# Will this change to a Trainium2 kernel pass its check?

The kernel runs 3 model parts in a row (gptneo, yuan, nllbd) on the 8 cores of one Trainium2 chip. It is written with Tile and Bass and kept as a source tree under src/, which a build step joins into one file. The check builds it, runs it in the instruction-level simulator with the race detector on, and compares the outputs with a reference. The source before the change passes.

## The change

~~~diff
--- a/src/nllbd/plan.py
+++ b/src/nllbd/plan.py
@@ -47,5 +47,5 @@
     PLAN[f"bias_{b}"] = ([P, COLUMNS[b] // P], FP32, "act", 30 * KB + 320 + i * 128)
 PLAN["mean_a"] = ([P, COLUMNS["a"]], BF16, "keys", 62 * KB)
 PLAN["mean_c"] = ([P, COLUMNS["c"]], BF16, "keys", 63 * KB + 512)
-PLAN["mean_m"] = ([P, COLUMNS["m"]], BF16, "act", 36 * KB + 320)
+PLAN["mean_m"] = ([P, COLUMNS["m"]], BF16, "act", 24 * KB + 512)
 
--- a/src/nllbd/weights.py
+++ b/src/nllbd/weights.py
@@ -11,20 +11,20 @@
         table.spread(raw[:, i, :], f"nllbd_b_{name}", skip_group_check=True)
     env.nc.scalar.copy(out=out[:], in_=raw[:])
     return {"a": out[:, 0, :], "c": out[:, 1, :], "m": out[:, 2, :]}
-def load(env, place, tiles, *names):
+def load(env, place, tiles, *names, run=None):
     whole = lambda t: t[:]
     sources = {
         "w_a": [(lambda t, n=n: t[:, :, n * HE : (n + 1) * HE], rows(env, w)) for n, w in enumerate(("w_q", "w_k", "w_v"))],
         "wo": [(whole, env.ins["nllbd_w_o"][:, :])],
-        "mem": [(whole, env.ins["nllbd_mem"].rearrange("(i p) d -> p i d", i=SB))],
+        "mem": [(lambda t, i=i: t[:, i, :], env.ins["nllbd_mem"][i * P : (i + 1) * P, :]) for i in range(SB)],
         "wck": [(whole, memory_rows(env, "w_ck"))],
         "wcv": [(whole, memory_rows(env, "w_cv"))],
         "w_c": [(whole, rows(env, "w_cq"))],
         "wco": [(whole, env.ins["nllbd_w_co"][:, :])],
         "w_m": [(whole, rows(env, "w_up"))],
-        "down": [(whole, env.ins["nllbd_w_down"].rearrange("(c p) d -> p c d", c=KU))],
+        "down": [(lambda t, c=c: t[:, c, :], env.ins["nllbd_w_down"][c * P : (c + 1) * P, :]) for c in range(KU)],
     }
     for name in names:
         tiles[name] = place(name)
-        env.stream.load(tiles[name], *((cut(tiles[name]), src) for cut, src in sources[name]))
+        env.stream.load(tiles[name], *((cut(tiles[name]), src) for cut, src in sources[name]), run=None if name == "w_m" else run)
 
--- a/src/schedule.py
+++ b/src/schedule.py
@@ -111,7 +111,7 @@
     mean, bias = fold("a", mid)
     mine = yuan("own")
     yuan_hand.settle(env, got, own, mine, 0)
-    gath = yuan_hand.announce(env, yuan, got, own, mine)
+    gath = yuan_gath = yuan_hand.announce(env, yuan, got, own, mine)
     center.subtract(env, mid, mean)
     env.warm.spin(18)
     raw = attend.banks(env, "a", P)
@@ -121,7 +121,7 @@
     late = yuan_hand.scatter(env, yuan, part, 1)
     base = hand.base(env, nllbd, mine[:, 0, :], output_bias["a"], "a")
     env.stream.hold(arrived)
-    weights.load(env, nllbd, tiles, "mem", "wck", "wcv", "w_c", "wco")
+    weights.load(env, nllbd, tiles, "mem", "wck", "wcv", "w_c", "wco", run=512)
     held = project.scaled(env, nllbd, out, small, "a")
     qT = attend.turn(env, nllbd, "qT_a", held[:, 0, :], bias[:, 0:1], 5, "dve")
     kT = attend.turn(env, nllbd, "kT_a", held[:, 1, :], bias[:, 1:2], 6, "act")
@@ -131,7 +131,6 @@
     mixT = attend.mixed(env, nllbd, p, [held[:, 2, :]], bias[:, 2:3], "a")
     part = hand.project(env, nllbd, "a", lambda n: [(mixT[:], tiles["wo"][:, n * 512 : (n + 1) * 512])])
     got = hand.scatter(env, nllbd, part, "a")
-    first = yuan_hand.output(env, yuan, gath)
     memT = nllbd("memT")
     for i in range(SB):
         memory.turn(env, nllbd, tiles, i, memT)
@@ -144,7 +143,7 @@
     small, arrived = project.scale(env, nllbd, gath, "c")
     base = hand.base(env, nllbd, x[:], output_bias["c"], "c")
     env.stream.hold(arrived)
-    weights.load(env, nllbd, tiles, "w_m", "down")
+    weights.load(env, nllbd, tiles, "w_m", "down", run=512)
     held = project.scaled(env, nllbd, out, small, "c")
     qT = attend.turn(env, nllbd, "qT_c", held[:, 0, :], bias[:, 0:1], 4, "dve")
     raw = attend.banks(env, "c", SB * P)
@@ -156,7 +155,7 @@
     got = hand.scatter(env, nllbd, part, "c")
     mid = center.gains(env, nllbd, second, tiles, "m")
     mean = center.means(env, nllbd, mid, "m")
-    env.warm.spin(12)
+    env.warm.spin(6)
     x, gath = hand.settle(env, nllbd, got, base, "c")
     bias = center.biases(env, nllbd, second, tiles, "m")
     center.subtract(env, mid, mean)
@@ -166,6 +165,7 @@
     small, arrived = project.scale(env, nllbd, gath, "m")
     base = hand.base(env, nllbd, x[:], output_bias["m"], "m")
     rest = yuan_hand.gather_rest(env, yuan, mine)
+    first = yuan_hand.output(env, yuan, yuan_gath)
     neo_hand.store(env, whole)
     held = project.scaled(env, nllbd, out, small, "m")
     hidT = hidden.turn(env, nllbd, held, bias)
~~~

## Review

The change moves mean_m, splits loads with run=512, moves yuan_hand.output after gather_rest, and shortens a spin. Which files does src/ hold, so that the placement plan, the stream loader and the hand module can be opened?

~~~text
$ wc -l src/*
    1 src/NAME
  206 src/build.py
   44 src/common/arena.py
   23 src/common/consts.py
   15 src/common/env.py
   23 src/common/evac.py
   16 src/common/exchange.py
   14 src/common/handoff.py
   10 src/common/kinds.py
   20 src/common/norms.py
    4 src/common/order.py
   10 src/common/softmax.py
   32 src/common/stream.py
   43 src/common/vectors.py
   13 src/common/warm.py
   16 src/gptneo/config.py
   14 src/gptneo/down.py
   49 src/gptneo/hand.py
   29 src/gptneo/norm.py
   26 src/gptneo/plan.py
   13 src/gptneo/up.py
   17 src/gptneo/weights.py
    8 src/main.py
   48 src/nllbd/attend.py
   32 src/nllbd/center.py
   18 src/nllbd/config.py
   42 src/nllbd/hand.py
   14 src/nllbd/hidden.py
   24 src/nllbd/memory.py
   50 src/nllbd/plan.py
   16 src/nllbd/prepare.py
   22 src/nllbd/project.py
   29 src/nllbd/weights.py
  176 src/schedule.py
   29 src/yuan/config.py
   46 src/yuan/hand.py
   12 src/yuan/keys.py
   38 src/yuan/plan.py
   29 src/yuan/project.py
   34 src/yuan/rope.py
   14 src/yuan/scores.py
   42 src/yuan/soft.py
   20 src/yuan/values.py
   25 src/yuan/weights.py
 1406 total
~~~

The listing shows the plans, src/common/stream.py and src/yuan/hand.py among the files. Which code orders the waits and queues of the stream loads, and what does its run argument mean?

~~~text
$ cat -n src/common/stream.py | sed -n '1,32p'
1	from src.common.order import wait_for
2	RING = 12
3	class Stream:
4	    def __init__(self, env):
5	        self.env = env
6	        self.sems = [env.tc.alloc_semaphore(f"stream{i}") for i in range(RING)]
7	        self.loads, self.gate = 0, None
8	    def load(self, tile, *pieces, run=None):
9	        self.together([(tile, pieces)], run=run)
10	        return tile
11	    def hold(self, instruction):
12	        self.gate = instruction
13	    def together(self, loads, side=None, run=None):
14	        tc, nc = self.env.tc, self.env.nc
15	        small = list(side[1]) if side else []
16	        share = -(-len(small) // len(loads))
17	        done, queue = {}, []
18	        for tile, pieces in [*loads, *([side] if side else [])]:
19	            sem = self.sems[self.loads % RING]
20	            self.loads += 1
21	            done[(sem, 16 * len(pieces))] = [tile]
22	            queue.append((sem, pieces))
23	        with tc.tile_critical(name=f"stream{self.loads}", done=done):
24	            if self.gate is not None:
25	                wait_for(tc, tc.active_crit_inst, self.gate, "the stream leaves the DMA engines to the exchange")
26	                self.gate = None
27	            for sem, pieces in queue[: len(loads)]:
28	                for out, src in pieces:
29	                    nc.sync.dma_start(out=out, in_=src, max_dma_last_dim=run).then_inc(sem, 16)
30	                for out, src in small[:share]:
31	                    nc.sync.dma_start(out=out, in_=src).then_inc(queue[-1][0], 16)
32	                small = small[share:]
~~~

The listing gave src/nllbd/plan.py fifty lines. Which bytes of region act does mean_m get before and after the change, and which other tiles are placed there?

~~~text
$ cat -n src/nllbd/plan.py | sed -n '1,50p'
1	from src.common.arena import KB
2	from src.common.kinds import BF16, CORES, FP32, P
3	from src.nllbd.config import COLUMNS, D, HE, KD, KU, SB, SOURCE, UNITS
4	PLAN = {
5	    "w_a": ([P, KD, 3 * HE], BF16, "keys", 0),
6	    "wo": ([P, D], BF16, "keys", 6 * KB),
7	    "w_c": ([P, KD, HE], BF16, "keys", 8 * KB),
8	    "wco": ([P, D], BF16, "keys", 10 * KB),
9	    "wck": ([P, KD, HE], BF16, "keys", 12 * KB),
10	    "wcv": ([P, KD, HE], BF16, "keys", 14 * KB),
11	    "w_m": ([P, KD, UNITS], BF16, "keys", 16 * KB),
12	    "down": ([P, KU, D], BF16, "keys", 24 * KB),
13	    "mem": ([P, SB, D], BF16, "keys", 32 * KB),
14	    "memT": ([P, KD, SOURCE], BF16, "keys", 38 * KB),
15	    "kcT": ([P, SOURCE], BF16, "keys", 44 * KB),
16	    "vc": ([P, SB, HE], BF16, "keys", 44 * KB + 768),
17	    "mid_a": ([P, KD, 3 * HE], BF16, "keys", 46 * KB),
18	    "mid_c": ([P, KD, HE], BF16, "keys", 52 * KB),
19	    "mid_m": ([P, KD, UNITS], BF16, "keys", 54 * KB),
20	    "res": ([P, 3, P], FP32, "vectors", 2 * KB),
21	    "proj_a": ([P, 3, HE], BF16, "act", 0),
22	    "proj_c": ([P, 1, HE], BF16, "act", 768),
23	    "proj_m": ([P, KU, P], BF16, "act", 1 * KB),
24	    "qT_a": ([P, P], BF16, "act", 2 * KB),
25	    "kT_a": ([P, P], BF16, "act", 2 * KB + 256),
26	    "qT_c": ([P, P], BF16, "act", 2 * KB + 512),
27	    "p_a": ([P, 2, P], BF16, "act", 4 * KB),
28	    "p_c": ([P, 2, SOURCE], BF16, "act", 4 * KB + 512),
29	    "pT_a": ([P, 2, P], BF16, "act", 6 * KB),
30	    "pT_c": ([P, 2 * SB, P], BF16, "act", 6 * KB + 512),
31	    "mixT_a": ([P, P], BF16, "act", 8 * KB),
32	    "mixT_c": ([P, P], BF16, "act", 8 * KB + 256),
33	    "hidT": ([P, KU, P], BF16, "act", 9 * KB),
34	    "last": ([P, P], BF16, "act", 10 * KB),
35	    "every": ([P, CORES, P], BF16, "qkv", 20 * KB),
36	}
37	for i, b in enumerate("acm"):
38	    at = i * 6656
39	    PLAN[f"part_{b}"] = ([P, CORES, P], BF16, "qkv", at)
40	    PLAN[f"got_{b}"] = ([P, CORES, P], BF16, "qkv", at + 2048)
41	    PLAN[f"gath_{b}"] = ([P, CORES, 70], FP32, "qkv", at + 4096)
42	    PLAN[f"msg_{b}"] = ([P, 70], FP32, "qkv", at + 6336)
43	    PLAN[f"x_{b}"] = ([P, P], FP32, "act", 26 * KB + 512 + i * 1024)
44	    PLAN[f"base_{b}"] = ([P, P], FP32, "act", 27 * KB + i * 1024)
45	    PLAN[f"base16_{b}"] = ([P, P], BF16, "act", 29 * KB + 512 + i * 256)
46	    PLAN[f"small_{b}"] = ([P, 16], FP32, "act", 30 * KB + 256 + i * 128)
47	    PLAN[f"bias_{b}"] = ([P, COLUMNS[b] // P], FP32, "act", 30 * KB + 320 + i * 128)
48	PLAN["mean_a"] = ([P, COLUMNS["a"]], BF16, "keys", 62 * KB)
49	PLAN["mean_c"] = ([P, COLUMNS["c"]], BF16, "keys", 63 * KB + 512)
50	PLAN["mean_m"] = ([P, COLUMNS["m"]], BF16, "act", 36 * KB + 320)
~~~

The listing gave src/schedule.py 176 lines. In what order do the stages around the changed lines stand, from line 97 to the end?

~~~text
$ cat -n src/schedule.py | sed -n '97,176p'
97	    for g in range(PIECES):
98	        values.piece(env, mix, vals[g], pz, g)
99	        if g == 0:
100	            values.new_position(env, mix, v_new, diag)
101	        if g == PIECES // 2:
102	            whole = neo_hand.output(env, neo, gath)
103	        if g >= PIECES - 4:
104	            env.warm.spin(2)
105	    mixT = values.finish(env, yuan, mix)
106	    part = yuan_hand.project(env, yuan, mixT, wo, 0)
107	    got = yuan_hand.scatter(env, yuan, part, 0)
108	    mid = center.gains(env, nllbd, second, tiles, "a")
109	    part = yuan_hand.project(env, yuan, mixT, wo, 1)
110	    fold = lambda block, mid: (center.means(env, nllbd, mid, block), center.biases(env, nllbd, second, tiles, block))
111	    mean, bias = fold("a", mid)
112	    mine = yuan("own")
113	    yuan_hand.settle(env, got, own, mine, 0)
114	    gath = yuan_hand.announce(env, yuan, got, own, mine)
115	    center.subtract(env, mid, mean)
116	    env.warm.spin(18)
117	    raw = attend.banks(env, "a", P)
118	    attend.masks(env, raw, env.consts.mask[:])
119	    out = project.product(env, gath, mid, "a", (0, 1, 4))
120	    small, arrived = project.scale(env, nllbd, gath, "a")
121	    late = yuan_hand.scatter(env, yuan, part, 1)
122	    base = hand.base(env, nllbd, mine[:, 0, :], output_bias["a"], "a")
123	    env.stream.hold(arrived)
124	    weights.load(env, nllbd, tiles, "mem", "wck", "wcv", "w_c", "wco")
125	    held = project.scaled(env, nllbd, out, small, "a")
126	    qT = attend.turn(env, nllbd, "qT_a", held[:, 0, :], bias[:, 0:1], 5, "dve")
127	    kT = attend.turn(env, nllbd, "kT_a", held[:, 1, :], bias[:, 1:2], 6, "act")
128	    attend.scores(env, raw, qT, kT, masked=True)
129	    p = attend.soft(env, nllbd, raw, small, "a")
130	    env.warm.spin(8)
131	    mixT = attend.mixed(env, nllbd, p, [held[:, 2, :]], bias[:, 2:3], "a")
132	    part = hand.project(env, nllbd, "a", lambda n: [(mixT[:], tiles["wo"][:, n * 512 : (n + 1) * 512])])
133	    got = hand.scatter(env, nllbd, part, "a")
134	    first = yuan_hand.output(env, yuan, gath)
135	    memT = nllbd("memT")
136	    for i in range(SB):
137	        memory.turn(env, nllbd, tiles, i, memT)
138	    mid = center.gains(env, nllbd, second, tiles, "c")
139	    x, gath = hand.settle(env, nllbd, got, base, "a")
140	    mean, bias = fold("c", mid)
141	    center.subtract(env, mid, mean)
142	    kcT = memory.keys(env, nllbd, tiles, memT, second.col("nllbd_b_ck"))
143	    out = project.product(env, gath, mid, "c", (0,))
144	    small, arrived = project.scale(env, nllbd, gath, "c")
145	    base = hand.base(env, nllbd, x[:], output_bias["c"], "c")
146	    env.stream.hold(arrived)
147	    weights.load(env, nllbd, tiles, "w_m", "down")
148	    held = project.scaled(env, nllbd, out, small, "c")
149	    qT = attend.turn(env, nllbd, "qT_c", held[:, 0, :], bias[:, 0:1], 4, "dve")
150	    raw = attend.banks(env, "c", SB * P)
151	    attend.scores(env, raw, qT, kcT)
152	    p = attend.soft(env, nllbd, raw, small, "c")
153	    vc = memory.values(env, nllbd, tiles, memT)
154	    mixT = attend.mixed(env, nllbd, p, [vc[:, i, :] for i in range(SB)], second.col("nllbd_b_cv"), "c")
155	    part = hand.project(env, nllbd, "c", lambda n: [(mixT[:], tiles["wco"][:, n * 512 : (n + 1) * 512])])
156	    got = hand.scatter(env, nllbd, part, "c")
157	    mid = center.gains(env, nllbd, second, tiles, "m")
158	    mean = center.means(env, nllbd, mid, "m")
159	    env.warm.spin(12)
160	    x, gath = hand.settle(env, nllbd, got, base, "c")
161	    bias = center.biases(env, nllbd, second, tiles, "m")
162	    center.subtract(env, mid, mean)
163	    yuan_hand.settle(env, late, own, mine, 1)
164	    env.warm.spin(10)
165	    out = project.product(env, gath, mid, "m", (0, 1))
166	    small, arrived = project.scale(env, nllbd, gath, "m")
167	    base = hand.base(env, nllbd, x[:], output_bias["m"], "m")
168	    rest = yuan_hand.gather_rest(env, yuan, mine)
169	    neo_hand.store(env, whole)
170	    held = project.scaled(env, nllbd, out, small, "m")
171	    hidT = hidden.turn(env, nllbd, held, bias)
172	    part = hand.project(env, nllbd, "m", lambda n: [(hidT[:, c, :], tiles["down"][:, c, n * 512 : (n + 1) * 512]) for c in range(4)])
173	    yuan_hand.store(env, first, rest)
174	    got = hand.scatter(env, nllbd, part, "m")
175	    env.warm.spin(24)
176	    hand.finish(env, nllbd, got, base)
~~~

The listing gave src/yuan/hand.py 46 lines. What do announce, output and gather_rest read and write?

~~~text
$ cat -n src/yuan/hand.py | sed -n '1,46p'
1	from src.common import evac
2	from src.common.handoff import columns_sum, rows_sum, stream_block
3	from src.common.kinds import BF16, CORES, P
4	from src.common.norms import block_stats
5	from src.yuan.config import HEADS
6	def project(env, place, mixT, wo, half):
7	    nc = env.nc
8	    part = place(f"part{half}")
9	    for n in range(2):
10	        y = env.arena.bank(f"yuan_y{half}{n}", n, [P, 4, P])
11	        for h in range(HEADS):
12	            at = (half * 2 + n) * 512
13	            nc.tensor.matmul(y[:], lhsT=mixT[:, h, :], rhs=wo[:, h, at : at + 512], start=h == 0, stop=h == HEADS - 1)
14	        evac.copy(nc, "act" if n else "dve", part[:, n * 4 : (n + 1) * 4, :], y[:])
15	    return part
16	def scatter(env, place, part, half):
17	    got = place(f"got{half}")
18	    env.exchange.scatter(got[:], part[:])
19	    return got
20	def settle(env, got, residual, own, half):
21	    total = env.arena.bank(f"yuan_total{half}", 2, [P, P])
22	    rows_sum(env, total[:], got, [(env.consts.eye[:], residual[:, half, :])])
23	    evac.copy(env.nc, "dve", own[:, half, :], total[:])
24	def announce(env, place, got, residual, own):
25	    msg, gath = place("msg"), place("gath")
26	    block_stats(env.nc, msg[:, 64:70], own[:, 0, :])
27	    turned = env.arena.bank("yuan_own_turned", 3, [P, P])
28	    columns_sum(env, turned[:], got, [(residual[:, 0, :], env.consts.eye[:])])
29	    evac.copy(env.nc, "act", msg[:, 0:64].bitcast(BF16), turned[:])
30	    env.exchange.gather(gath[:], msg[:])
31	    return gath
32	def gather_rest(env, place, own):
33	    rest = place("rest")
34	    env.exchange.gather(rest[:], own[:, 1, :])
35	    return rest
36	def output(env, place, gath):
37	    out = place("first")
38	    turned = env.arena.bank("yuan_out", 7, [P, CORES, P], BF16)
39	    for r in range(CORES):
40	        env.nc.tensor.transpose(turned[:, r, :], stream_block(gath, r), env.consts.eye[:])
41	    evac.copy(env.nc, "act", out[:], turned[:])
42	    return out
43	def store(env, first, rest):
44	    dst = env.outs[1].rearrange("t (h r n) -> t h r n", h=2, n=P)
45	    env.nc.sync.dma_start(out=dst[:, 0], in_=first[:])
46	    env.nc.sync.dma_start(out=dst[:, 1], in_=rest[:])
~~~

The plan of nllbd showed an offset placement per tile. Open hazards: mean_m sharing bytes in act, gath and first living later, PSUM bank 7 for yuan_out, stream counts with more pieces and run, and engine order. Which bytes does src/yuan/plan.py give gath, first, rest and own?

~~~text
$ cat -n src/yuan/plan.py | sed -n '1,38p'
1	from src.common.arena import KB
2	from src.common.kinds import BF16, CORES, FP32, P
3	from src.yuan.config import BLOCKS, E, HE, HEADS, KD, KEY_PIECES, PAST, PIECE, PIECES, POSITIONS, QKV_PIECE, QUADS, RUN, STAGES
4	PLAN = {
5	    "cos": ([P, 64], FP32, "const", 2368),
6	    "sin": ([P, 64], FP32, "const", 2624),
7	    "nsin": ([P, 64], FP32, "const", 2880),
8	    "wo": ([P, HEADS, 2048], BF16, "wo", 0),
9	    "rot_a": ([P, 4, E], FP32, "act", 0),
10	    "rot_b": ([P, 4, E], FP32, "act", 2 * KB),
11	    "qk": ([P, 4, E], BF16, "act", 4 * KB),
12	    "v_new": ([P, HEADS, E], BF16, "act", 5 * KB),
13	    "qT": ([P, P, HEADS], BF16, "act", 5 * KB + 512),
14	    "scores": ([P, HEADS, P], FP32, "act", 6 * KB),
15	    "p": ([P, HEADS, PAST], BF16, "act", 7 * KB),
16	    "pz": ([P, QUADS, RUN, BLOCKS], BF16, "act", 8 * KB + 512),
17	    "diag": ([P, HEADS, P], BF16, "act", 10 * KB + 512),
18	    "mixT": ([P, HEADS, P], BF16, "act", 11 * KB),
19	    "small": ([P, 32], FP32, "act", 11 * KB + 512),
20	    "scratch": ([P, E], FP32, "act", 2 * KB),
21	    "part0": ([P, CORES, P], BF16, "act", 12 * KB),
22	    "part1": ([P, CORES, P], BF16, "act", 14 * KB),
23	    "got0": ([P, CORES, P], BF16, "act", 16 * KB),
24	    "got1": ([P, CORES, P], BF16, "act", 18 * KB),
25	    "first": ([P, CORES, P], BF16, "act", 20 * KB),
26	    "rest": ([P, CORES, P], BF16, "act", 22 * KB),
27	    "own": ([P, 2, P], BF16, "act", 35 * KB + 512),
28	    "msg": ([P, 70], FP32, "act", 36 * KB),
29	    "gath": ([P, CORES, 70], FP32, "act", 36 * KB + 320),
30	}
31	for i in range(KD // QKV_PIECE):
32	    PLAN[f"qkv{i}"] = ([P, QKV_PIECE, 3, HE], BF16, "qkv", i * QKV_PIECE * 3 * HE * 2)
33	for h in range(HEADS):
34	    PLAN[f"keys{h}"] = ([P, P, PAST], BF16, "keys", h * 32 * KB)
35	for g in range(KEY_PIECES):
36	    PLAN[f"stage{g}"] = ([P, POSITIONS, E], BF16, "big", 32 * KB + g % STAGES * 4 * KB)
37	for g in range(PIECES):
38	    PLAN[f"vals{g}"] = ([P, PIECE, RUN, E], BF16, "big", g * 4 * KB)
~~~

The listing gave src/gptneo/plan.py 26 lines. Which bytes of act and qkv does it give its tiles, in particular those stored late by neo_hand.store?

~~~text
$ cat -n src/gptneo/plan.py | sed -n '1,26p'
1	from src.common.arena import KB
2	from src.common.kinds import BF16, CORES, FP32, P
3	from src.gptneo.config import D, KD, KU, OWN, UNITS, UP_PIECE
4	PLAN = {
5	    "x": ([P, D], BF16, "act", 0),
6	    "xn": ([P, D], BF16, "act", 4 * KB),
7	    "hT": ([P, KD, P], BF16, "act", 8 * KB),
8	    "hidT": ([P, KU, P], BF16, "act", 12 * KB),
9	    "part": ([P, CORES, OWN], BF16, "act", 14 * KB),
10	    "got": ([P, CORES, OWN], BF16, "act", 18 * KB),
11	    "xown": ([P, 2, P], BF16, "act", 22 * KB),
12	    "pick": ([P, 2], BF16, "act", 22 * KB + 512),
13	    "own": ([P, 2, P], BF16, "act", 24 * KB),
14	    "square": ([P, OWN], FP32, "act", 24 * KB + 512),
15	    "msg": ([P, 129], FP32, "act", 25 * KB + 512),
16	    "gath": ([P, CORES, 129], FP32, "act", 26 * KB + 512),
17	    "whole": ([P, 2, CORES, P], BF16, "act", 30 * KB + 640),
18	    "stats": ([P, 4, 6], FP32, "act", 34 * KB + 640),
19	    "mv": ([P, 2], FP32, "act", 34 * KB + 736),
20	    "rstd": ([P, 1], FP32, "act", 34 * KB + 768),
21	    "shift": ([P, 1], FP32, "act", 34 * KB + 800),
22	}
23	for k in range(KD // UP_PIECE):
24	    PLAN[f"up{k}"] = ([P, UP_PIECE, UNITS], BF16, "big", 32 * KB + k * UP_PIECE * UNITS * 2)
25	for c in range(KU):
26	    PLAN[f"down{c}"] = ([P, D], BF16, "big", c * D * 2)
~~~

The plan of nllbd showed sizes in symbols. Which values do COLUMNS, SB, KU, KD, HE and UNITS have in src/nllbd/config.py?

~~~text
$ cat -n src/nllbd/config.py | sed -n '1,18p'
1	from src.common.kinds import CORES, P
2	D = 1024
3	KD = D // P
4	HEADS = 16 // CORES
5	E = 64
6	HE = HEADS * E
7	SOURCE = 384
8	SB = SOURCE // P
9	UNITS = 4096 // CORES
10	KU = UNITS // P
11	EPS = 1e-5
12	SCALE = 0.125
13	C8 = ("core_a", "core_b", "hbm")
14	SHARDS = {f"nllbd_{w}": (None, C8) for w in ("w_q", "w_k", "w_v", "w_cq", "w_ck", "w_cv", "w_up")}
15	SHARDS |= {f"nllbd_{w}": (C8, None) for w in ("w_o", "w_co", "w_down")}
16	SHARDS |= {f"nllbd_{b}": (C8,) for b in ("b_q", "b_k", "b_v", "b_o", "b_cq", "b_ck", "b_cv", "b_co", "b_up", "b_down")}
17	COLUMNS = {"a": 3 * HE, "c": HE, "m": UNITS}
18	BIASES = {"a": ("b_q", "b_k", "b_v"), "c": ("b_cq",), "m": ("b_up",)}
~~~

The hand read showed yuan_out in bank 7. Which PSUM banks do the tiles of src/ take, so that holders of bank 7 between the old and new places of yuan_out can be named?

~~~text
$ grep -rnE 'bank\(|bank =' src
src/gptneo/down.py:6:    banks = [env.arena.bank(f"neo_y{n}", 2 + n, [P, 4, P]) for n in range(4)]
src/gptneo/norm.py:20:        turned = env.arena.bank(f"neo_turned{i}", 6 + i, [P, 8, P], BF16)
src/gptneo/hand.py:24:    total = env.arena.bank("neo_total", 0, [P, HALVES, P])
src/gptneo/hand.py:25:    turned = env.arena.bank("neo_own_turned", 1, [P, HALVES, P])
src/gptneo/hand.py:43:        turned = env.arena.bank(f"neo_out{h}", 6 + h, [P, CORES, P], BF16)
src/gptneo/up.py:5:    banks = [env.arena.bank(f"neo_pre{i}", i, [P, 4, P], FP32) for i in range(2)]
src/gptneo/up.py:8:            bank = banks[c // 4]
src/nllbd/hand.py:14:        y = env.arena.bank(f"nllbd_y_{block}{n}", n, [P, 4, P])
src/nllbd/hand.py:27:    total = env.arena.bank(f"nllbd_total_{block}", 2, [P, P])
src/nllbd/hand.py:31:    turned = env.arena.bank(f"nllbd_own_{block}", 3, [P, P])
src/nllbd/hand.py:38:    total = env.arena.bank("nllbd_total_m", 2, [P, P])
src/nllbd/project.py:11:    outs = [env.arena.bank(f"nllbd_proj_{block}{i}", bank, [P, n]) for i, bank in enumerate(banks)]
src/nllbd/memory.py:5:    turned = env.arena.bank(f"nllbd_mem{i}", 6 + i % 2, [P, KD, P], BF16)
src/nllbd/memory.py:11:    raw = env.arena.bank("nllbd_kc", 6, [HE, SOURCE])
src/nllbd/memory.py:18:    raw = env.arena.bank("nllbd_vc", 7, [P, SB, HE])
src/nllbd/weights.py:9:    raw = env.arena.bank("nllbd_res", 5, [P, 3, P])
src/nllbd/prepare.py:14:    banks = [env.arena.bank(f"nllbd_lift_{block}{i}", 6 + i, [P, n]) for i in range(2)]
src/nllbd/attend.py:6:    turned = env.arena.bank(f"nllbd_{name}_turned", bank, [P, P], BF16)
src/nllbd/attend.py:12:    return env.arena.bank(f"nllbd_scores_{block}", 2, [P, HEADS, 512])[:, :, :n]
src/nllbd/attend.py:36:    mix = env.arena.bank(f"nllbd_mix_{block}", 5, [HE, P])
src/nllbd/attend.py:38:        turned = env.arena.bank(f"nllbd_pT_{block}{h}", 4 - 4 * h, [P, blocks, P], BF16)
src/nllbd/hidden.py:8:        turned = env.arena.bank(f"nllbd_hid{i}", 2 + i, [P, KU // 2, P], BF16)
src/nllbd/center.py:12:    raw = env.arena.bank(f"nllbd_mean_{block}", 6, [P, n])
src/nllbd/center.py:21:    raw = env.arena.bank(f"nllbd_bias_{block}", 7, [P, n])
src/schedule.py:96:    mix = values.bank(env)
src/common/warm.py:11:        out = self.env.arena.bank(f"warm{self.count}", bank, [P, WIDTH])
src/common/arena.py:33:    def bank(self, name, first, shape, dtype=FP32):
src/common/vectors.py:5:        self.env, self.name, self.bank = env, name, bank
src/common/vectors.py:26:        turned = self.env.arena.bank(f"{self.name}_turned", self.bank, [P, P], BF16)
src/yuan/soft.py:31:    turned = env.arena.bank("yuan_p_turned", 4, [P, RUN, P], BF16)
src/yuan/hand.py:10:        y = env.arena.bank(f"yuan_y{half}{n}", n, [P, 4, P])
src/yuan/hand.py:21:    total = env.arena.bank(f"yuan_total{half}", 2, [P, P])
src/yuan/hand.py:27:    turned = env.arena.bank("yuan_own_turned", 3, [P, P])
src/yuan/hand.py:38:    turned = env.arena.bank("yuan_out", 7, [P, CORES, P], BF16)
src/yuan/values.py:4:def bank(env):
src/yuan/values.py:5:    return env.arena.bank("yuan_mix", 5, [P, P, HEADS])
src/yuan/project.py:17:    return env.arena.bank("yuan_qk", 0, [P, 4, 2, 64]), env.arena.bank("yuan_v", 1, [P, HE])
src/yuan/rope.py:7:    raw = env.arena.bank("yuan_angles", 4, [P, 2, 64])
src/yuan/rope.py:29:    turned = env.arena.bank("yuan_q_turned", 1, [P, HEADS, P], BF16)
src/yuan/scores.py:5:    return [env.arena.bank(f"yuan_raw{h}", 2 + h, [P, P]) for h in range(HEADS)]
(42 lines in all)
~~~

Those reads showed mean_m as [P, 512] BF16, 1024 bytes from act 24 KB + 512, on neo square, while yuan gath lies on the old bytes. Which names does src/nllbd/weights.py import and how are rows cut?

~~~text
$ cat -n src/nllbd/weights.py | sed -n '1,29p'
1	from src.common.kinds import P
2	from src.nllbd.config import HE, KD, KU, SB
3	def rows(env, name):
4	    return env.ins[f"nllbd_{name}"].rearrange("(r p) c -> p r c", p=P)
5	def memory_rows(env, name):
6	    return env.ins[f"nllbd_{name}"].rearrange("(p k) c -> p k c", k=KD)
7	def residual_biases(env, place, table):
8	    out = place("res")
9	    raw = env.arena.bank("nllbd_res", 5, [P, 3, P])
10	    for i, name in enumerate(("o", "co", "down")):
11	        table.spread(raw[:, i, :], f"nllbd_b_{name}", skip_group_check=True)
12	    env.nc.scalar.copy(out=out[:], in_=raw[:])
13	    return {"a": out[:, 0, :], "c": out[:, 1, :], "m": out[:, 2, :]}
14	def load(env, place, tiles, *names):
15	    whole = lambda t: t[:]
16	    sources = {
17	        "w_a": [(lambda t, n=n: t[:, :, n * HE : (n + 1) * HE], rows(env, w)) for n, w in enumerate(("w_q", "w_k", "w_v"))],
18	        "wo": [(whole, env.ins["nllbd_w_o"][:, :])],
19	        "mem": [(whole, env.ins["nllbd_mem"].rearrange("(i p) d -> p i d", i=SB))],
20	        "wck": [(whole, memory_rows(env, "w_ck"))],
21	        "wcv": [(whole, memory_rows(env, "w_cv"))],
22	        "w_c": [(whole, rows(env, "w_cq"))],
23	        "wco": [(whole, env.ins["nllbd_w_co"][:, :])],
24	        "w_m": [(whole, rows(env, "w_up"))],
25	        "down": [(whole, env.ins["nllbd_w_down"].rearrange("(c p) d -> p c d", c=KU))],
26	    }
27	    for name in names:
28	        tiles[name] = place(name)
29	        env.stream.load(tiles[name], *((cut(tiles[name]), src) for cut, src in sources[name]))
~~~

The plan showed neo square, msg and gath beside the new bytes of mean_m. Which lines of src/gptneo/hand.py write and read them, and what does store read late?

~~~text
$ cat -n src/gptneo/hand.py | sed -n '1,49p'
1	from concourse import bass
2	from src.common import evac
3	from src.common.handoff import columns_sum, rows_sum, stream_block
4	from src.common.softmax import preload_exp
5	from src.common.kinds import ACT, BF16, CORES, P
6	from src.gptneo.config import HALVES
7	flat = lambda t: t[:].rearrange("p h n -> p (h n)")
8	def own_parts(env, place, x, table, pid):
9	    copy = env.nc.gpsimd.tensor_copy
10	    xown, pick = place("xown"), place("pick")
11	    for h in range(HALVES):
12	        at = table.at["gptneo_b_down"] + h * CORES
13	        copy(out=xown[:, h, :], in_=x[:, bass.ds(pid * P + h * P * CORES, P)])
14	        copy(out=pick[:, h : h + 1], in_=env.consts.eye[:, bass.ds(pid + at, 1)])
15	    return xown, pick
16	def scatter(env, place, part):
17	    got = place("got")
18	    env.exchange.scatter(got[:], part[:])
19	    return got
20	def settle(env, place, got, table, parts):
21	    nc, eye = env.nc, env.consts.eye
22	    xown, pick = parts
23	    own, msg, square = place("own"), place("msg"), place("square")
24	    total = env.arena.bank("neo_total", 0, [P, HALVES, P])
25	    turned = env.arena.bank("neo_own_turned", 1, [P, HALVES, P])
26	    out = msg[:, 0:128].bitcast(BF16).rearrange("p (h n) -> p h n", h=HALVES)
27	    for h in range(HALVES):
28	        half, bias = got[:, :, h * P : (h + 1) * P], pick[:, h : h + 1].to_broadcast([P, P])
29	        rows_sum(env, total[:, h, :], half, [(eye[:], xown[:, h, :]), (bias, table.rows[:])], clears=h == 0)
30	    nc.vector.tensor_copy(out=own[:], in_=total[:])
31	    nc.scalar.activation(out=square[:], in_=flat(own), func=ACT.Square, accum_out=msg[:, 128:129])
32	    preload_exp(env)
33	    for h in range(HALVES):
34	        half, bias = got[:, :, h * P : (h + 1) * P], pick[:, h : h + 1].to_broadcast([P, P])
35	        columns_sum(env, turned[:, h, :], half, [(xown[:, h, :], eye[:]), (table.rows[:], bias)], clears=h == 0)
36	        evac.copy(nc, "dve", out[:, h, :], turned[:, h, :])
37	    gath = place("gath")
38	    env.exchange.gather(gath[:], msg[:])
39	    return own, gath
40	def output(env, place, gath):
41	    nc, whole = env.nc, place("whole")
42	    for h in range(HALVES):
43	        turned = env.arena.bank(f"neo_out{h}", 6 + h, [P, CORES, P], BF16)
44	        for r in range(CORES):
45	            nc.tensor.transpose(turned[:, r, :], stream_block(gath, r, h), env.consts.eye[:])
46	        evac.copy(nc, "act" if h else "dve", whole[:, h, :, :], turned[:])
47	    return whole
48	def store(env, whole):
49	    env.nc.sync.dma_start(out=env.outs[0][:, :], in_=whole[:].rearrange("p h r n -> p (h r n)"))
~~~

The bank grep showed warm banks set by a variable. Which bank does src/common/warm.py use, and does it hold anything that a shorter spin would change?

~~~text
$ cat -n src/common/warm.py | sed -n '1,13p'
1	from src.common.kinds import BF16, P
2	WIDTH = 256
3	class Warm:
4	    def __init__(self, env):
5	        self.env = env
6	        self.zeros = env.arena.tile("warm_zeros", [P, WIDTH], BF16, "const", 3200)
7	        env.nc.vector.memset(self.zeros[:], 0.0)
8	        self.count = 0
9	    def spin(self, n, bank=7):
10	        self.count += 1
11	        out = self.env.arena.bank(f"warm{self.count}", bank, [P, WIDTH])
12	        for _ in range(n):
13	            self.env.nc.tensor.matmul(out[:], lhsT=self.env.consts.eye[:], rhs=self.zeros[:], start=True, stop=True, skip_group_check=True)
~~~

The reads showed that nllbd/weights.py imports P, KU and SB, and square is an ACT output. Two points stay open: the unit of max_dma_last_dim, and the release rule of Tile for overlapping tiles. Does the changed kernel pass the check?

## Verdict

1. The change delays yuan_hand.output to after gather_rest, moves mean_m, cuts mem and down into several transfers with run=512, and shortens one spin.
2. Memory of gath: it holds 2240 bytes from act 36 KB + 320. Before, mean_m took the first 1024 of those bytes and had to follow output. Now mean_m lies at 24 KB + 512 for 1024 bytes; no other entry of the three plans covers gath's bytes, so the late reads find it intact.
3. New bytes of mean_m: neo own ends at 24 KB + 512 (2*128*2 = 512 bytes), and neo msg starts at 25 KB + 512. Only neo square shares them; settle writes it on the scalar engine long before, and no listed line reads it.
4. first, at 20 to 22 KB: the nllbd plan places nothing in act there.
5. Bank 7: bias_m and the spin of 10 come before yuan_out, the spin of 24 after; the product of block m uses banks 0 and 1, hidden 2 and 3. These waits point backwards in program order, so no cycle appears.
6. Counts: mem adds 48 and down 64, equal to 16*len(pieces). The slices cover the same rows.
7. The heaviest risk is gath against mean_m, which the move closes. Still open, weighed as small: the unit of run, not shown, and Tile's overlap rule, not opened.

Forecast: passes.

## The check

~~~text
tile_stack_gptneo_yuan_nllbd.py: 41 modules, 1226 lines
Relative error of output 0 in the simulator: 2.730e-03
Relative error of output 1 in the simulator: 4.072e-03
Relative error of output 2 in the simulator: 7.039e-03
1 passed
~~~

## What the pass rests on

The check answered that the changed kernel passes, with relative errors up to 7.039e-03. Safety seems to rest most on mean_m leaving the bytes of yuan gath, which output now reads after mean_m is placed. What does the check say when mean_m alone goes back to act 36 KB + 320?

The new offset of mean_m keeps 1024 bytes off yuan gath, which starts at act 36 KB + 320. In schedule.py center.means places mean_m before yuan_hand.output, whose transposes read gath last. On the old offset mean_m would need the slot of gath, while those transposes stand later on the tensor engine, behind product m, which needs mid_m after the subtraction of mean_m. The write of mean_m and the release of gath would then likely wait on each other, and Tile's scheduler would likely stop.

~~~diff
--- a/src/nllbd/plan.py
+++ b/src/nllbd/plan.py
@@ -47,5 +47,5 @@
     PLAN[f"bias_{b}"] = ([P, COLUMNS[b] // P], FP32, "act", 30 * KB + 320 + i * 128)
 PLAN["mean_a"] = ([P, COLUMNS["a"]], BF16, "keys", 62 * KB)
 PLAN["mean_c"] = ([P, COLUMNS["c"]], BF16, "keys", 63 * KB + 512)
-PLAN["mean_m"] = ([P, COLUMNS["m"]], BF16, "act", 24 * KB + 512)
+PLAN["mean_m"] = ([P, COLUMNS["m"]], BF16, "act", 36 * KB + 320)
 
~~~

deadlock: the build should stop in Tile's scheduler, likely with nllbd_mean_m waiting for a slot that yuan_gath still holds.

~~~text
tile_stack_gptneo_yuan_nllbd.py: 41 modules, 1226 lines
E   concourse.bass_interp.DeadlockException: Deadlock detected!
E   Tile nllbd_mean_m_2260 (needed by I-2261, InstActivation from src/common/evac.py:9) is waiting for a slot of tag 'nllbd_mean_m' (without tag= or offset=, a tile's tag is its name) of pool 'arena' (bufs=1); live tiles on the bytes of that tag's free slots: yuan_gath_1864.
E   If tiles on the same bytes must be live at the same time, give one of them other bytes, for example with offset= or a larger ring window.
Core 0 deadlocked waiting for tile slot nllbd_mean_m_2260 (space=SB, bytes=131072, tag=Some("nllbd_mean_m_arena_95")) in I-2261
(cores stuck: [0]; every core's waits and its program are in check.log)
1 failed
~~~

## Why

The change moves yuan_hand.output, whose transposes read yuan gath, in src/schedule.py from before center.means for block m to after gather_rest. In src/nllbd/plan.py it moves mean_m from act 36 KB + 320, where yuan gath also starts, to 24 KB + 512. The changed kernel passed. With the old offset alone restored, the build stopped in Tile's scheduler: nllbd_mean_m waited for a slot while yuan_gath was live on its bytes. That run isolates the offset; the split loads, run=512 and the shorter spin were not tested alone.

In these versions, mean_m on gath's bytes held with output's reads of gath written before center.means for block m and failed with them written after it, while mean_m on separate bytes held with the later reads.

Read before the verdict: src/common/stream.py:1-32, src/nllbd/plan.py:1-50, src/schedule.py:97-176, src/yuan/hand.py:1-46, src/yuan/plan.py:1-38, src/gptneo/plan.py:1-26, src/nllbd/config.py:1-18, src/nllbd/weights.py:1-29, src/gptneo/hand.py:1-49, src/common/warm.py:1-13.
